# Will this change to a Trainium2 kernel pass its check?

The kernel runs 4 model parts in a row (deberta, fastc, griffin, zamba) on the 8 cores of one Trainium2 chip. It is written with Tile and Bass and kept as a source tree under src/, which a build step joins into one file. The check builds it, runs it in the instruction-level simulator with the race detector on, and compares the outputs with a reference. The source before the change passes.

## The change

~~~diff
--- /dev/null
+++ b/src/common/spread.py
@@ -0,0 +1,11 @@
+from src.common.window import ROWS
+def rows(g, table, pieces, outs, picked, spread_a, spread_d):
+    nc = g.nc
+    for lane, cols, bank, at in pieces:
+        out = g.arena.bank(bank)[0:ROWS, at : at + cols.stop - cols.start]
+        nc.tensor.matmul(out, lhsT=g.c.pick[:, lane, 0:ROWS], rhs=table[:, cols], start=True, stop=True).then_inc(picked, 1)
+    for engine, src, out, count in outs:
+        on, copy, sem = (nc.scalar, nc.scalar.copy, spread_a) if engine == "act" else (nc.vector, nc.vector.tensor_copy, spread_d)
+        on.wait_ge(picked, count)
+        copy(out, src).then_inc(sem, 1)
+
--- a/src/common/stream.py
+++ b/src/common/stream.py
@@ -25,8 +25,12 @@
         load(g, n, g.loads[n], calm)
 def free(g, n, reader):
     reader.then_inc(g.ring.freed[n % TURNS], 1)
-def sent(g, source):
-    g.nc.sync.clobber_nop([g.nc.sync.lower_ap(source)])
+def sent(g, us):
+    sp, issued = g.nc.sync, g.sem.pool[3]
+    with g.tc.tile_critical(name="sent", done={(issued, 1): []}):
+        g.nc.gpsimd.nop().then_inc(issued, 1)
+        sp.wait_ge(issued, 1)
+        sp.nop(cycle_cnt=int(us * 1200))
 def arrived(g, first):
     first.then_inc(g.ring.calm, 1)
 def load(g, n, pieces, calm):
--- a/src/deberta/load.py
+++ b/src/deberta/load.py
@@ -1,9 +1,9 @@
 import concourse.bass as bass
 from src.common import stream, window
 from src.common.arena import BF16, P, WEIGHTS, recut
-from src.common.window import ROWS
+from src.common.consts import LANES
 from src.deberta.config import E, FC, KC
-from src.deberta.plan import B_A, B_DOWN, B_O, B_UP, G_A, W_DOWN, W_O, W_QKV, W_UP
+from src.deberta.plan import B_A, B_DOWN, B_O, B_UP, G_A, W_DOWN, W_O, W_QKV, W_UP, WIDE
 RAW = 3 * E * KC
 def first(g):
     d, act = g.deberta, g.nc.scalar
@@ -32,14 +32,9 @@
         nc.gpsimd.memset(t, 0.0)
     items = [(d.far_b[:], hankel(g, d.far_b, 1, 384 - 384 * odd)), g.c.core()]
     items += [(d.xr[at : at + n, :], w("x")[bass.ds(first, n), :]) for first, n, at in window.pieces(g.c.pid)]
-    items += [(d.flat[lane : lane + 1, :], w(n)[:].unsqueeze(0)) for n, lane in (("b_o", B_O), ("b_down", B_DOWN))]
+    items += [(d.flat[LANES[i] : LANES[i] + 1, :], w(n)[:].unsqueeze(0)) for n, i in {"b_o": B_O, "b_down": B_DOWN, **WIDE}.items()]
     stream.bring(g, "de_small", g.sem.small[7], nc.sync, items)
     stream.feed(g, W_O, W_UP + 2)
-def late(g):
-    d = g.deberta
-    stream.sent(g, d.mixt[:])
-    items = [(d.wide[0:ROWS, i, :], g.ins["deberta_" + n][:].unsqueeze(0).partition_broadcast(ROWS)) for i, n in enumerate(("g_a", "b_a", "g_m", "b_m"))]
-    stream.bring(g, "de_wide", g.sem.small[4], g.nc.sync, items)
 def hankel(g, out, row, first):
     far = g.ins["deberta_pos_bias"]
     view = far[row : row + 1, bass.ds(first, P)] if isinstance(row, int) else far[bass.ds(row, 1), bass.ds(first, P)]
--- a/src/deberta/mix.py
+++ b/src/deberta/mix.py
@@ -1,16 +1,20 @@
-from src.common import clock, norms, stream
+from src.common import clock, norms, spread, stream
 from src.common.window import ROWS
 from src.deberta.config import D, EPS, KC
-from src.deberta.plan import B_A, B_O, G_A, W_O
+from src.deberta.plan import B_A, B_O, G_A, W_O, WIDE
 LEFT, RIGHT = slice(0, 512), slice(512, 768)
 def sums(g):
     return g.arena.bank(0)[0:ROWS, :], g.arena.bank(1)[0:ROWS, 0:256]
 def run(g):
     nc, d, arena = g.nc, g.deberta, g.arena
-    summed, s = g.sem.pe[0], g.sem.norm
+    summed, picked, s = *g.sem.pe[:2], g.sem.norm
+    spread_a, spread_d = g.sem.act[0], g.sem.dve[0]
     left, right = sums(g)
     done = {
         (summed, 2): [d.mixr[:], d.w_o[:], d.flat[:], d.xr[:], g.c.pick[:]],
+        (picked, 8): [],
+        (spread_a, 3): [d.wide[:], *arena.held(2, 4)],
+        (spread_d, 3): [d.wide[:], *arena.held(3, 5, 7)],
         (s.tallied, 4): [d.bn[:]],
         (s.rooted, 1): [g.c.root[:]],
         (s.shifted, 1): [d.mv[:]],
@@ -21,19 +25,31 @@
         (s.fed_a, 2): [d.x1t[:], *arena.held(5)],
     }
     with g.tc.tile_critical(name="de_mix", done=done):
-        add_up(g, (left, right), summed)
+        add_up(g, (left, right), summed, picked, spread_a, spread_d)
         norms.moments(g, 0, ((left, (summed, 1)), (right, (summed, 2))), d.bn, d.mv, EPS)
         norms.centre(g, 0, (("dve", left, d.cen[:, LEFT]), ("act", right, d.cen[:, RIGHT])), d.mv)
         clock.keep(g, 6, 7)
         parts = ((range(0, 4), 4, (s.centred_d, 1), "dve"), (range(4, 6), 5, (s.centred_a, 1), "act"))
         norms.flip(g, 0, d.cen[:], parts, d.x1t, d.cols[:, G_A : G_A + KC], d.cols[:, B_A : B_A + KC])
-def add_up(g, outs, summed):
+def wide(g, picked, spread_a, spread_d):
+    d, arena = g.deberta, g.arena
+    n = [WIDE[v] for v in ("g_a", "b_a", "g_m", "b_m")]
+    pieces = [(n[0], LEFT, 2, 0), (n[1], LEFT, 3, 0), (n[2], LEFT, 4, 0), (n[3], LEFT, 5, 0)]
+    pieces += [(n[i], RIGHT, 2 + 5 * (i // 2), i % 2 * 256) for i in range(4)]
+    bank = lambda b: arena.bank(b)[0:ROWS, :]
+    both = lambda b: bank(b).rearrange("t (i f) -> t i f", i=2)
+    out = lambda i: d.wide[0:ROWS, i, LEFT]
+    spread.rows(g, d.flat, pieces[:4], [("act", bank(2), out(0), 1), ("dve", bank(3), out(1), 2), ("act", bank(4), out(2), 3), ("dve", bank(5), out(3), 4)], picked, spread_a, spread_d)
+    g.nc.tensor.wait_ge(spread_a, 1)
+    spread.rows(g, d.flat, pieces[4:], [("act", both(2), d.wide[0:ROWS, 0:2, RIGHT], 6), ("dve", both(7), d.wide[0:ROWS, 2:4, RIGHT], 8)], picked, spread_a, spread_d)
+def add_up(g, outs, summed, picked, spread_a, spread_d):
     pe, d = g.nc.tensor, g.deberta
     for out, cols in zip(outs, (LEFT, RIGHT)):
         pe.matmul(out, lhsT=g.c.eye[0:ROWS, 0:ROWS], rhs=d.xr[:, cols], start=True, stop=False)
     bias = lambda out, cols: pe.matmul(out, lhsT=g.c.pick[:, B_O, 0:ROWS], rhs=d.flat[:, cols], start=False, stop=cols is RIGHT)
     bias(outs[0], LEFT)
-    clock.keep(g, 6, 24)
+    wide(g, picked, spread_a, spread_d)
+    clock.keep(g, 6, 16)
     for out, cols in zip(outs, (LEFT, RIGHT)):
         for r in range(8):
             last = pe.matmul(out, lhsT=d.mixr[:, r, :], rhs=d.w_o[:, r * D + cols.start : r * D + cols.stop], start=False, stop=cols is LEFT and r == 7)
--- a/src/deberta/plan.py
+++ b/src/deberta/plan.py
@@ -3,6 +3,7 @@
 from src.common.window import LEFT, RIGHT, ROWS
 from src.deberta.config import D, E, FC, KC, T
 B_O, B_DOWN = 0, 1
+WIDE = {"g_a": 2, "b_a": 3, "g_m": 4, "b_m": 5}
 B_Q, B_K, B_V, G_A, B_A, B_UP = 0, 1, 2, 3, 9, 15
 COLS = 39
 W_QKV, W_O, W_UP, W_DOWN = 0, 1, 2, 5
--- a/src/fastc/load.py
+++ b/src/fastc/load.py
@@ -3,8 +3,8 @@
 from src.common.arena import P
 from src.common.consts import LANES
 from src.common.window import OWN, ROWS
-from src.fastc.config import KC, REACH, TAPS
-from src.fastc.plan import COLS, FLAT, NCOLS, TAP
+from src.fastc.config import D, KC, REACH, TAPS
+from src.fastc.plan import COLS, FLAT, NCOLS, TAP, WIDE
 def run(g):
     f = g.fastc
     g.nc.gpsimd.memset(f.flat[:], 0.0)
@@ -16,8 +16,8 @@
         items += [(f.turn[at : at + n, i, :], w(name)[bass.ds(first, n), :]) for i, name in enumerate(("cos", "sin"))]
     stream.bring(g, "fc_small", g.sem.small[8], g.nc.sync, items)
 def late(g):
-    f = g.fastc
-    items = [(f.wide[0:ROWS, i, :], g.ins["fastc_" + n][:].unsqueeze(0).partition_broadcast(ROWS)) for i, n in enumerate(("g_out", "b_out"))]
+    flat = g.deberta.flat
+    items = [(flat[LANES[i] : LANES[i] + 1, 0:D], g.ins["fastc_" + n][:].unsqueeze(0)) for n, i in WIDE.items()]
     stream.bring(g, "fc_wide", g.sem.small[1], g.nc.sync, items)
 def prepare(g):
     nc, f = g.nc, g.fastc
--- a/src/fastc/plan.py
+++ b/src/fastc/plan.py
@@ -7,6 +7,7 @@
 COLS |= {"b_f1up": TAP + TAPS * KC, "b_f2up": TAP + TAPS * KC + FC, "b_pw1": TAP + TAPS * KC + 2 * FC}
 NCOLS = COLS["b_pw1"] + 2 * KC
 FLAT = {n: i for i, n in enumerate(("b_f1down", "b_q", "b_k", "b_v", "b_f2down", "b_o", "b_pw2"))}
+WIDE = {"g_out": 2, "b_out": 3}
 F1_UP, F1_DOWN, W_QKV, W_MID, W_PW2, F2_UP, F2_DOWN = 8, 10, 12, 13, 14, 15, 17
 CONSTS = {
     "rows": (0, [P, P], BF16),
--- a/src/fastc/project.py
+++ b/src/fastc/project.py
@@ -1,10 +1,10 @@
 from concourse import mybir
-from src.common import stream
+from src.common import spread, stream
 from src.common.arena import BF16
 from src.common.window import MINE, ROWS
 from src.fastc.config import D, EPS2, KC, STREAM
 from src.fastc.half import fed, norm, norm_done
-from src.fastc.plan import FLAT, W_PW2, W_QKV
+from src.fastc.plan import FLAT, W_PW2, W_QKV, WIDE
 ALU = mybir.AluOpType
 Q, K, V = range(3)
 def keys(g):
@@ -35,6 +35,7 @@
     made, turned = g.sem.pe[:2]
     filed = g.sem.act[0]
     spun, doubled = g.sem.dve[:2]
+    picked, spread_a = g.sem.pe[2], g.sem.act[1]
     w, w_pw2 = stream.slot(g, W_QKV), stream.slot(g, W_PW2)
     done = {
         (doubled, 1): [w_pw2[:]],
@@ -42,6 +43,8 @@
         (spun, 4): [f.by[:], f.turn[:], *arena.held(2)],
         (turned, 1): [f.qk[:], g.c.eye[:]],
         (filed, 2): [f.qz[:], *arena.held(5)],
+        (picked, 2): [g.deberta.flat[:]],
+        (spread_a, 2): [f.wide[:], *arena.held(0, 4)],
     }
     with g.tc.tile_critical(name="fc_queries", done=done):
         make(g, Q, 2, made, None)
@@ -51,6 +54,9 @@
         for i in range(2):
             lanes = slice(i * 64, i * 64 + 64)
             nc.scalar.copy(f.qz[lanes, i::2, :], out[lanes]).then_inc(filed, 1)
+        pieces = [(i, slice(0, D), bank, 0) for i, bank in zip(WIDE.values(), (0, 4))]
+        outs = [("act", arena.bank(bank)[0:ROWS, :], f.wide[0:ROWS, i, :], i + 1) for i, bank in enumerate((0, 4))]
+        spread.rows(g, g.deberta.flat, pieces, outs, picked, spread_a, None)
         nc.vector.tensor_scalar(w_pw2[:, 0 : KC * D], w_pw2[:, 0 : KC * D], 2.0, None, ALU.mult).then_inc(doubled, 1)
 def make(g, n, bank, made, waits):
     pe, f, w = g.nc.tensor, g.fastc, stream.slot(g, W_QKV)
--- a/src/schedule.py
+++ b/src/schedule.py
@@ -42,11 +42,11 @@
     with Exchange(g.tc, de_sends.heads_outs(g)) as x:
         de_attend.run(g)
         de_sends.heads(g, x)
+    stream.sent(g, 1.0)
     g.c.picks()
     fc_load.clear(g)
     gr_load.clear(g)
     tables.fetch(g, ACT.Gelu_apprx_tanh)
-    de_load.late(g)
     de_mix.run(g)
     stream.feed(g, 5, 11)
     fc_load.prepare(g)
@@ -57,6 +57,7 @@
 def fastc(g):
     fc_half.run(g, 1)
     tables.fetch(g, ACT.Exp)
+    fc_load.late(g)
     za_load.run(g)
     with Exchange(g.tc, fc_sends.keys_outs(g) + de_sends.rows_outs(g)) as x:
         fc_project.keys(g)
@@ -64,9 +65,7 @@
         de_sends.rows(g, x, 2)
     fc_project.queries(g)
     fc_attend.run(g)
-    stream.feed(g, 15, 18, 2)
-    fc_load.late(g)
-    stream.feed(g, 19, 22, 2)
+    stream.feed(g, 15, 22, 2)
     tables.fetch(g, ACT.Sigmoid)
     fc_conv.run(g)
     stream.feed(g, 23, 24)
~~~

## Review

The diff replaces the clobber in stream.sent with a tile_critical named sent, which uses g.sem.pool[3]. What do the lines of src/common/stream.py around sent show about feed, bring and load, and which queues do they use?

~~~text
$ cat -n src/common/stream.py | sed -n '1,70p'
1	from types import SimpleNamespace
2	from src.common.arena import BF16, P, WEIGHTS, recut
3	UNIT = 2048
4	TURNS = 8
5	PLACES = (
6	    (0, 2, ()), (2, 3, ()), (5, 3, ()), (8, 3, ()), (11, 3, ()), (14, 3, ()),
7	    (17, 3, ()), (20, 3, ()), (23, 2, ()), (25, 2, ()), (0, 2, (0,)), (2, 2, (1,)),
8	    (4, 3, (1, 2)), (7, 3, (2, 3)), (10, 1, (3,)), (11, 2, (4,)), (13, 2, (4, 5)), (15, 2, (5,)),
9	    (17, 2, (6,)), (19, 3, (6, 7)), (22, 3, (7, 8)), (0, 3, (10, 11)), (3, 3, (11, 12)), (6, 2, (12, 13)),
10	    (8, 3, (13, 14)), (11, 3, (15, 16)), (14, 3, (16, 17)), (17, 2, (18,)), (19, 2, (19,)), (21, 2, (19, 20)),
11	    (23, 4, (9, 20)), (0, 4, (21, 22)), (4, 2, (22,)), (6, 2, (23,)),
12	)
13	def ring(nc, tc, arena):
14	    put = lambda n, first, units: arena.put(f"load{n}", [P, units * UNIT], BF16, WEIGHTS[0] + first * UNIT * 2)
15	    return SimpleNamespace(
16	        slots=[put(n, first, units) for n, (first, units, _) in enumerate(PLACES)],
17	        landed=[tc.alloc_semaphore(f"landed{i}") for i in range(TURNS)],
18	        freed=[tc.alloc_semaphore(f"freed{i}") for i in range(TURNS)],
19	        calm=tc.alloc_semaphore("calm"),
20	    )
21	def slot(g, n):
22	    return g.ring.slots[n]
23	def feed(g, first, last, calm=0):
24	    for n in range(first, last + 1):
25	        load(g, n, g.loads[n], calm)
26	def free(g, n, reader):
27	    reader.then_inc(g.ring.freed[n % TURNS], 1)
28	def sent(g, source):
29	    g.nc.sync.clobber_nop([g.nc.sync.lower_ap(source)])
30	def arrived(g, first):
31	    first.then_inc(g.ring.calm, 1)
32	def load(g, n, pieces, calm):
33	    sp, tensor = g.nc.sync, slot(g, n)
34	    landed = g.ring.landed[n % TURNS]
35	    with g.tc.tile_critical(name=f"load{n}", done={(landed, 16 * len(pieces)): [tensor[:]]}):
36	        if calm:
37	            sp.wait_ge(g.ring.calm, calm)
38	        for m in PLACES[n][2]:
39	            sp.wait_ge(g.ring.freed[m % TURNS], m // TURNS + 1)
40	        for first, view, *rest in pieces:
41	            lane, step = rest or (0, view.shape[-1])
42	            out = tensor[lane : lane + view.shape[0], first : first + 1]
43	            runs = [[step, view.shape[1]]] if len(view.shape) == 3 else []
44	            sp.dma_start(out=recut(out, [out.ap[0], *runs, [1, view.shape[-1]]]), in_=view).then_inc(landed, 16)
45	def rows(w, lo, hi):
46	    return w[lo * P : hi * P, :].rearrange("(k p) n -> p k n", p=P)
47	def cols(w, at, n):
48	    return w[:, at : at + n].rearrange("(k p) n -> p k n", p=P)
49	def rows_inner(w):
50	    return w[:, :].rearrange("(p k) n -> p k n", p=P)
51	def bring(g, name, sem, queue, items):
52	    done = {(sem, 16 * len(items)): list({out.tensor.name: g.arena.whole(out) for out, _ in items}.values())}
53	    with g.tc.tile_critical(name=name, done=done):
54	        for out, view in items:
55	            queue.dma_start(out=out, in_=view).then_inc(sem, 16)
~~~

Lines 51-55 of stream.py show bring issuing its DMAs in a critical whose done lists just the destination tiles; feed waits on ring.freed. In src/schedule.py, what is the order of sections around the new sent call, de_mix.run and the moved fc_load.late?

~~~text
$ cat -n src/schedule.py | sed -n '1,80p'
1	from concourse import mybir
2	from src.common import stream, tables
3	from src.common.arena import BF16, WORK
4	from src.common.consts import Consts
5	from src.common.exchange import Exchange
6	from src.common.window import OWN
7	from src.deberta import attend as de_attend, ffn as de_ffn, load as de_load, mix as de_mix, plan as de_plan, project as de_project, sends as de_sends
8	from src.fastc import attend as fc_attend, close as fc_close, conv as fc_conv, half as fc_half, load as fc_load, plan as fc_plan, project as fc_project, sends as fc_sends
9	from src.griffin import enter as gr_enter, load as gr_load, mlp as gr_mlp, plan as gr_plan, recur as gr_recur, rows as gr_rows, sends as gr_sends
10	from src.zamba import close as za_close, enter as za_enter, load as za_load, mix as za_mix, plan as za_plan, sends as za_sends
11	ACT = mybir.ActivationFunctionType
12	def place(g):
13	    g.loads = de_plan.loads(g.ins) | fc_plan.loads(g.ins) | gr_plan.loads(g.ins)
14	    shift = lambda plan, by: {n: (at + by, *rest) for n, (at, *rest) in plan.items()}
15	    fc_at = max(de_plan.END, za_plan.END)
16	    gr_at = fc_at + fc_plan.END
17	    work = gr_at + gr_plan.END
18	    lay = lambda name, consts, at, plan: g.arena.lay(name, shift(consts, at) | shift(plan, work), WORK)
19	    g.deberta = lay("de", de_plan.CONSTS, 0, de_plan.WORK)
20	    g.fastc = lay("fc", fc_plan.CONSTS, fc_at, fc_plan.WORK)
21	    g.griffin = lay("gr", gr_plan.CONSTS, gr_at, gr_plan.WORK)
22	    g.zamba = lay("za", za_plan.CONSTS, 0, za_plan.WORK)
23	    dram = lambda name, shape: g.nc.dram_tensor(name, shape, BF16)
24	    g.y_all = [dram("y0_all", [8, OWN, 768]), dram("y1_all", [8, OWN, 512]), dram("y2_all", [512, 8, 128])]
25	def run(g):
26	    place(g)
27	    g.c = Consts(g.nc, g.arena)
28	    g.c.index()
29	    de_load.first(g)
30	    g.c.made()
31	    g.loads |= za_plan.loads(g.ins, g.c.pid)
32	    de_load.slots(g)
33	    de_load.run(g)
34	    deberta(g)
35	    fastc(g)
36	    griffin(g)
37	    zamba(g)
38	def deberta(g):
39	    de_project.run(g)
40	    g.c.turned()
41	    fc_load.run(g)
42	    with Exchange(g.tc, de_sends.heads_outs(g)) as x:
43	        de_attend.run(g)
44	        de_sends.heads(g, x)
45	    g.c.picks()
46	    fc_load.clear(g)
47	    gr_load.clear(g)
48	    tables.fetch(g, ACT.Gelu_apprx_tanh)
49	    de_load.late(g)
50	    de_mix.run(g)
51	    stream.feed(g, 5, 11)
52	    fc_load.prepare(g)
53	    de_ffn.run(g)
54	    stream.feed(g, 12, 14)
55	    gr_load.run(g)
56	    tables.fetch(g, ACT.Silu)
57	def fastc(g):
58	    fc_half.run(g, 1)
59	    tables.fetch(g, ACT.Exp)
60	    za_load.run(g)
61	    with Exchange(g.tc, fc_sends.keys_outs(g) + de_sends.rows_outs(g)) as x:
62	        fc_project.keys(g)
63	        fc_sends.keys(g, x)
64	        de_sends.rows(g, x, 2)
65	    fc_project.queries(g)
66	    fc_attend.run(g)
67	    stream.feed(g, 15, 18, 2)
68	    fc_load.late(g)
69	    stream.feed(g, 19, 22, 2)
70	    tables.fetch(g, ACT.Sigmoid)
71	    fc_conv.run(g)
72	    stream.feed(g, 23, 24)
73	    fc_half.run(g, 2)
74	    stream.feed(g, 25, 27)
75	def griffin(g):
76	    gr_load.prepare(g)
77	    tables.fetch(g, ACT.Gelu_apprx_tanh)
78	    with Exchange(g.tc, gr_sends.u_outs(g) + fc_sends.rows_outs(g)) as x:
79	        fc_close.run(g)
80	        gr_enter.scale(g)
~~~

From the diff, tiles wide and flat, their bank claims and the semaphores of g.sem are at issue: which lines of src/ name wide, flat, sem.pool or pick?

~~~text
$ grep -rnE '\.wide|\.flat\b|"flat"|"wide"|sem\.pool|c\.pick|LANES|def picks|"pick"' src
src/griffin/recur.py:8:LANES = (BLOCK, TAIL_AT)
src/griffin/recur.py:16:        (made, 6): [r.us0[:], r.us1[:], r.w_gate[:], r.w_gate_tail[:], r.flat[:], g.c.ones[:], *arena.held(7)],
src/griffin/recur.py:50:                last = pe.matmul(out, lhsT=r.flat[:, 0:SIDE_BY_SIDE], rhs=g.c.ones[:, 0 : 3 * OWN], start=False, stop=True)
src/griffin/recur.py:69:    for i, lanes in enumerate(LANES):
src/griffin/recur.py:80:    for i, lanes in enumerate(LANES):
src/griffin/recur.py:84:    for i, lanes in enumerate(LANES):
src/griffin/rows.py:15:    rooted = g.sem.pool[0]
src/griffin/rows.py:20:        (summed, 2): [r.mixr[:], r.tail_mixr[:], r.x[:], r.flat[:], g.c.pick[:], *(t[:] for t in w)],
src/griffin/rows.py:67:        first = pe.matmul(out, lhsT=g.c.pick[:, 0, 0:OWN], rhs=r.flat[:, SIDE_BY_SIDE + h * 512 : SIDE_BY_SIDE + (h + 1) * 512], start=True, stop=False)
src/griffin/plan.py:16:    "flat": (640, [P, SIDE_BY_SIDE + D], BF16),
src/griffin/enter.py:12:    turned, squared, shrunk, gained, rooted = g.sem.pe[0], g.sem.act[0], *g.sem.dve[:2], g.sem.pool[0]
src/griffin/load.py:9:    for t in (r.rows, r.flat, r.w_gate_tail):
src/griffin/load.py:22:    items += [(cut(r.flat, 0, at), own(n)[:, :, CUT:]) for n, at in (("b_r", slice(0, TAIL)), ("b_i", TAIL_AT))]
src/griffin/load.py:23:    items += [(r.flat[0:1, SIDE_BY_SIDE:], w("b_o")[:].unsqueeze(0))]
src/deberta/mix.py:13:        (summed, 2): [d.mixr[:], d.w_o[:], d.flat[:], d.xr[:], g.c.pick[:]],
src/deberta/mix.py:34:    bias = lambda out, cols: pe.matmul(out, lhsT=g.c.pick[:, B_O, 0:ROWS], rhs=d.flat[:, cols], start=False, stop=cols is RIGHT)
src/deberta/project.py:14:    packed = g.sem.pool[0]
src/deberta/plan.py:14:    "flat": (5280, [P, D], BF16),
src/deberta/plan.py:15:    "wide": (6816, [P, 4, D], BF16),
src/deberta/ffn.py:20:        (summed, 1): [g.c.ones[:], d.hid[:], d.hi[:], d.lo[:], d.flat[:], g.c.pick[:], g.c.eye[:], *(w[:] for w in d.w_down)],
src/deberta/ffn.py:24:        (shaped, 4): [d.y[:], d.res[:], d.mv[:], d.wide[:], *arena.held(0)],
src/deberta/ffn.py:37:            last = pe.matmul(out, lhsT=g.c.pick[:, B_DOWN, 0:ROWS], rhs=d.flat[:, cols], start=False, stop=True)
src/deberta/ffn.py:46:        dve.scalar_tensor_tensor(d.res[:, cols], out, mean, d.wide[0:ROWS, 0, cols], ALU.subtract, ALU.mult).then_inc(kept, 1)
src/deberta/ffn.py:48:    dve.scalar_tensor_tensor(d.res[:], d.res[:], root, d.wide[0:ROWS, 1, :], ALU.mult, ALU.add).then_inc(kept, 1)
src/deberta/ffn.py:57:        dve.scalar_tensor_tensor(d.res[:, cols], out, mean, d.wide[0:ROWS, 2, cols], ALU.subtract, ALU.mult).then_inc(shaped, 1)
src/deberta/ffn.py:61:        dve.scalar_tensor_tensor(d.y[:, cols], d.res[:, cols], root, d.wide[0:ROWS, 3, cols], ALU.mult, ALU.add).then_inc(shaped, 1)
src/deberta/attend.py:14:    scaled = g.sem.pool[0]
src/deberta/load.py:31:    for t in (d.ka[E:P, :], d.kb[0:E, :], d.mixt[:], d.flat[:]):
src/deberta/load.py:35:    items += [(d.flat[lane : lane + 1, :], w(n)[:].unsqueeze(0)) for n, lane in (("b_o", B_O), ("b_down", B_DOWN))]
src/deberta/load.py:41:    items = [(d.wide[0:ROWS, i, :], g.ins["deberta_" + n][:].unsqueeze(0).partition_broadcast(ROWS)) for i, n in enumerate(("g_a", "b_a", "g_m", "b_m"))]
src/schedule.py:45:    g.c.picks()
src/schedule.py:101:        gr_mlp.wide(g, 0)
src/schedule.py:108:        gr_mlp.wide(g, 1)
src/common/consts.py:7:LANES = (0, 1, 2, 3, 4, 32, 33)
src/common/consts.py:25:        self.pick = put("pick", [P, len(LANES), P])
src/common/consts.py:46:    def picks(self):
src/common/consts.py:49:            lane = LANES[first]
src/fastc/close.py:13:        (shaped, 2): [f.y[:], f.t[:], f.mv[:], f.wide[:], *g.arena.held(STREAM)],
src/fastc/close.py:18:        dve.scalar_tensor_tensor(f.t[:], total, mean, f.wide[0:ROWS, 0, :], ALU.subtract, ALU.mult).then_inc(shaped, 1)
src/fastc/close.py:21:        dve.scalar_tensor_tensor(f.y[:], f.t[:], root, f.wide[0:ROWS, 1, :], ALU.mult, ALU.add).then_inc(shaped, 1)
(62 lines in all)
~~~

De flat lies at offset 5280 and wide at 6816, zamba is placed from 0 over deberta, and pick has seven lanes. Which partitions does each pick lane select in src/common/consts.py?

~~~text
$ cat -n src/common/consts.py | sed -n '1,70p'
1	import concourse.bass as bass
2	import numpy as np
3	from src.common.arena import BF16, CONSTS, F32, P
4	from src.common.window import LEFT, OWN, POSITIONS, ROWS
5	EDGE = 0
6	TABLE = ROWS
7	LANES = (0, 1, 2, 3, 4, 32, 33)
8	def core_table():
9	    t = np.zeros((8, TABLE), np.float32)
10	    for c in range(8):
11	        for i in range(ROWS):
12	            t[c, EDGE + i] = 0 <= OWN * c - LEFT + i < POSITIONS
13	    return t
14	class Consts:
15	    def __init__(self, nc, arena):
16	        self.nc = nc
17	        put = lambda name, shape, dtype=BF16: arena.place(CONSTS, name, shape, dtype)
18	        flip = np.eye(P, dtype=np.float32)
19	        eye, self.flipped = nc.inline_tensor(flip, name="eye_c"), nc.inline_tensor(flip[::-1].copy(), name="anti_c")
20	        self.eye32, self.anti32 = put("eye32", [P, P], F32), put("anti32", [P, P], F32)
21	        nc.scalar.dma_start(out=self.eye32[:], in_=eye[:, :])
22	        self.eye, self.anti, self.eye2 = (put(name, [P, P]) for name in ("eye", "anti", "eye2"))
23	        self.ones = put("ones", [P, 512])
24	        nc.gpsimd.memset(self.ones[:], 1.0)
25	        self.pick = put("pick", [P, len(LANES), P])
26	        self.warm = put("warm", [1, 1], F32)
27	        self.twice = put("twice", [P, 1], F32)
28	        self.root = put("root", [P, 1], F32)
29	        self.table = put("table", [P, TABLE], F32)
30	    def index(self):
31	        nc = self.nc
32	        self.pid, self.pid_of = nc.sync.partition_id(), {nc.vector: nc.vector.partition_id(), nc.gpsimd: nc.gpsimd.partition_id()}
33	    def made(self):
34	        nc = self.nc
35	        nc.scalar.dma_start(out=self.anti32[:], in_=self.flipped[:, :])
36	        nc.vector.tensor_copy(self.eye[:], self.eye32[:])
37	        nc.gpsimd.memset(self.warm[:], 0.0)
38	        nc.gpsimd.memset(self.twice[:], 1.0)
39	        nc.gpsimd.memset(self.twice[32:64, :], 2.0)
40	        nc.gpsimd.memset(self.root[:], -0.5)
41	    def core(self):
42	        core = self.nc.inline_tensor(core_table(), name="core_c")
43	        return self.table[:], core[bass.ds(self.pid, 1), :].partition_broadcast(P)
44	    def turned(self):
45	        self.nc.gpsimd.tensor_copy(self.anti[:], self.anti32[:])
46	    def picks(self):
47	        dve = self.nc.vector
48	        for first, count in ((0, 5), (5, 2)):
49	            lane = LANES[first]
50	            rows = self.eye[:, lane : lane + count].unsqueeze(2).to_broadcast([P, count, P])
51	            dve.tensor_copy(self.pick[:, first : first + count, :], rows)
52	        dve.tensor_scalar_mul(self.eye2[:], self.eye[:], 2.0)
~~~

From the schedule, zamba lies at offset 0 with deberta and za_load.run follows the moved fc_load.late. Which offsets do the tiles of the plans occupy, and do zamba tiles lie over bytes 5280 to 6816 of deberta flat?

~~~text
$ grep -rnE '^    "[a-z0-9_]+": \([0-9A-Z]|^(END|CONSTS|WORK|NCOLS|COLS) ' src
src/griffin/plan.py:7:NCOLS = 23
src/griffin/plan.py:9:CONSTS = {
src/griffin/plan.py:10:    "rows": (0, [P, P], BF16),
src/griffin/plan.py:11:    "cols": (256, [P, NCOLS], F32),
src/griffin/plan.py:12:    "half": (352, [P, 2], F32),
src/griffin/plan.py:13:    "decay": (384, [P, 3], F32),
src/griffin/plan.py:14:    "by_chunk": (416, [P, 2 + TAPS, CHUNKS], BF16),
src/griffin/plan.py:15:    "bias": (544, [P, 2, CHUNKS], F32),
src/griffin/plan.py:16:    "flat": (640, [P, SIDE_BY_SIDE + D], BF16),
src/griffin/plan.py:18:END = 2912
src/griffin/plan.py:19:WORK = {
src/griffin/plan.py:20:    "hs": (0, [ROWS, IN], BF16),
src/griffin/plan.py:21:    "ss": (1792, [ROWS, 4], F32),
src/griffin/plan.py:22:    "x": (1856, [OWN, IN], BF16),
src/griffin/plan.py:23:    "mixr": (2880, [P, CUT, OWN], BF16),
src/griffin/plan.py:24:    "tail_mixr": (3776, [P, CHUNKS - CUT, OWN], BF16),
src/griffin/plan.py:25:    "sq2": (4160, [OWN, 2, IN], F32),
src/griffin/plan.py:26:    "xh": (8256, [OWN, 2, D], BF16),
src/griffin/plan.py:27:    "hst": (8256, [P, 2, KI, ROWS], BF16),
src/griffin/plan.py:28:    "u": (9984, [P, CHUNKS, ROWS], BF16),
src/griffin/plan.py:29:    "uc0": (12160, [P, 4, OWN_ROWS], BF16),
src/griffin/plan.py:30:    "uc1": (12928, [P, 6, OWN_ROWS], BF16),
src/griffin/plan.py:31:    "u_block": (4160, [P, CUT, OWN_ROWS], BF16),
src/griffin/plan.py:32:    "u_tail": (5504, [P, CHUNKS - CUT, OWN_ROWS], BF16),
src/griffin/plan.py:33:    "side_block": (6080, [P, CUT, OWN_ROWS], BF16),
src/griffin/plan.py:34:    "side_tail": (7424, [P, CHUNKS - CUT, OWN_ROWS], BF16),
src/griffin/plan.py:35:    "ht": (12352, [P, KD, OWN], BF16),
src/griffin/plan.py:36:    "xt": (13376, [P, KD, OWN], BF16),
src/griffin/plan.py:37:    "act": (14848, [P, 2, 256], BF16),
src/griffin/plan.py:38:    "hid0": (15872, [P, KF, 256], BF16),
src/griffin/plan.py:39:    "hid1": (17408, [P, KF, 256], BF16),
src/griffin/plan.py:40:    "us0": (15872, [P, 8, 4 * OWN_ROWS], BF16),
src/griffin/plan.py:41:    "us1": (22016, [P, 8, 6 * OWN_ROWS], BF16),
src/griffin/plan.py:42:    "hs2": (20992, [P, 8, KD * OWN], BF16),
src/griffin/plan.py:43:    "u_own": (31232, [SIDE_BY_SIDE, 8, OWN_ROWS], BF16),
src/griffin/plan.py:44:    "tail_u": (32768, [SIDE_BY_SIDE, 8, OWN_ROWS], BF16),
src/griffin/plan.py:45:    "side_own": (34304, [SIDE_BY_SIDE, 8, OWN_ROWS], BF16),
src/griffin/plan.py:46:    "tail_side": (35840, [SIDE_BY_SIDE, 8, OWN_ROWS], BF16),
src/griffin/plan.py:47:    "mix": (37440, [P, T], BF16),
src/griffin/plan.py:48:    "tail_mix": (38464, [SIDE_BY_SIDE, T], BF16),
(180 lines in all)
~~~

From the import of norms in mix.py and the unchanged moments, centre and flip calls: which banks, semaphores and counts do these functions of src/common/norms.py use?

~~~text
$ cat -n src/common/norms.py | sed -n '1,75p'
1	from concourse import mybir
2	ACT, ALU = mybir.ActivationFunctionType, mybir.AluOpType
3	MEAN, VAR, ROOT, SHIFT = range(4)
4	def moments(g, n, pieces, bn, mv, eps):
5	    dve, pool, s, cuts = g.nc.vector, g.nc.gpsimd, g.sem.norm, len(pieces)
6	    first = n * (cuts + 2)
7	    for i, (piece, ready) in enumerate(pieces):
8	        if ready:
9	            dve.wait_ge(*ready)
10	        dve.bn_stats(bn[:, i, :], piece).then_inc(s.tallied, 1)
11	    dve.wait_ge(s.tallied, first + cuts)
12	    dve.bn_aggr(mv[:, MEAN : VAR + 1], bn[:, 0:cuts, :]).then_inc(s.tallied, 1)
13	    dve.wait_ge(s.tallied, first + cuts + 1)
14	    dve.tensor_scalar(mv[:, VAR : VAR + 1], mv[:, VAR : VAR + 1], eps, None, ALU.add).then_inc(s.tallied, 1)
15	    pool.wait_ge(s.tallied, first + cuts + 2)
16	    pool.tensor_tensor(mv[:, ROOT : ROOT + 1], mv[:, VAR : VAR + 1], g.c.root[0 : mv.shape[0], :], ALU.pow).then_inc(s.rooted, 1)
17	def centre(g, n, parts, mv):
18	    dve, act, s = g.nc.vector, g.nc.scalar, g.sem.norm
19	    dve.wait_ge(s.rooted, n + 1)
20	    if any(engine == "act" for engine, _, _ in parts):
21	        dve.tensor_scalar(mv[:, SHIFT : SHIFT + 1], mv[:, MEAN : MEAN + 1], mv[:, ROOT : ROOT + 1], -1.0, ALU.mult, ALU.mult).then_inc(s.shifted, 1)
22	        act.wait_ge(s.shifted, n + 1)
23	    for engine, v, out in parts:
24	        if engine == "dve":
25	            dve.tensor_scalar(out, v, mv[:, MEAN : MEAN + 1], mv[:, ROOT : ROOT + 1], ALU.subtract, ALU.mult).then_inc(s.centred_d, 1)
26	        else:
27	            act.activation(out, v, ACT.Identity, scale=mv[:, ROOT : ROOT + 1], bias=mv[:, SHIFT : SHIFT + 1]).then_inc(s.centred_a, 1)
28	def flip(g, n, rows, parts, out, gain, bias, func=ACT.Identity):
29	    pe, dve, act, s, count = g.nc.tensor, g.nc.vector, g.nc.scalar, g.sem.norm, rows.shape[0]
30	    for i, (blocks, bank, (ready, value), engine) in enumerate(parts):
31	        pe.wait_ge(ready, value)
32	        turned = [g.arena.bank(bank, rows.dtype)[:, j * 128 : j * 128 + count] for j in range(len(blocks))]
33	        for k, block in zip(blocks, turned):
34	            last = pe.transpose(block, rows[:, k * 128 : (k + 1) * 128], g.c.eye[0:count, 0:count])
35	        last.then_inc(s.flipped, 1)
36	        on = dve if engine == "dve" else act
37	        on.wait_ge(s.flipped, n * len(parts) + i + 1)
38	        for k, block in zip(blocks, turned):
39	            by, add = gain[:, k : k + 1], bias[:, k : k + 1]
40	            if engine == "dve":
41	                dve.tensor_scalar(out[:, k, :], block, by, add, ALU.mult, ALU.add).then_inc(s.fed_d, 1)
42	            else:
43	                act.activation(out[:, k, :], block, func, scale=by, bias=add).then_inc(s.fed_a, 1)
~~~

Lines 28-43 of norms.py: the tensor engine waits for the ready pair of a part, then transposes into its bank; bank 4 waits (centred_d, 1), which lines 23-25 raise on the vector engine. Open hazards: (a) bank 4 read by the new act copy, (b) bank 5 read by the dve copy, (c) zamba tiles over flat, (d) pool[3] reuse, (e) sync order. Does anything in the old mix.py make the tensor engine or vector engine wait for act?

~~~text
$ cat -n src/deberta/mix.py | sed -n '1,45p'
1	from src.common import clock, norms, stream
2	from src.common.window import ROWS
3	from src.deberta.config import D, EPS, KC
4	from src.deberta.plan import B_A, B_O, G_A, W_O
5	LEFT, RIGHT = slice(0, 512), slice(512, 768)
6	def sums(g):
7	    return g.arena.bank(0)[0:ROWS, :], g.arena.bank(1)[0:ROWS, 0:256]
8	def run(g):
9	    nc, d, arena = g.nc, g.deberta, g.arena
10	    summed, s = g.sem.pe[0], g.sem.norm
11	    left, right = sums(g)
12	    done = {
13	        (summed, 2): [d.mixr[:], d.w_o[:], d.flat[:], d.xr[:], g.c.pick[:]],
14	        (s.tallied, 4): [d.bn[:]],
15	        (s.rooted, 1): [g.c.root[:]],
16	        (s.shifted, 1): [d.mv[:]],
17	        (s.centred_d, 1): arena.held(0),
18	        (s.centred_a, 1): arena.held(0),
19	        (s.flipped, 2): [d.cen[:], g.c.eye[:], g.c.ones[:], *arena.held(6)],
20	        (s.fed_d, 4): [d.x1t[:], d.cols[:], *arena.held(4)],
21	        (s.fed_a, 2): [d.x1t[:], *arena.held(5)],
22	    }
23	    with g.tc.tile_critical(name="de_mix", done=done):
24	        add_up(g, (left, right), summed)
25	        norms.moments(g, 0, ((left, (summed, 1)), (right, (summed, 2))), d.bn, d.mv, EPS)
26	        norms.centre(g, 0, (("dve", left, d.cen[:, LEFT]), ("act", right, d.cen[:, RIGHT])), d.mv)
27	        clock.keep(g, 6, 7)
28	        parts = ((range(0, 4), 4, (s.centred_d, 1), "dve"), (range(4, 6), 5, (s.centred_a, 1), "act"))
29	        norms.flip(g, 0, d.cen[:], parts, d.x1t, d.cols[:, G_A : G_A + KC], d.cols[:, B_A : B_A + KC])
30	def add_up(g, outs, summed):
31	    pe, d = g.nc.tensor, g.deberta
32	    for out, cols in zip(outs, (LEFT, RIGHT)):
33	        pe.matmul(out, lhsT=g.c.eye[0:ROWS, 0:ROWS], rhs=d.xr[:, cols], start=True, stop=False)
34	    bias = lambda out, cols: pe.matmul(out, lhsT=g.c.pick[:, B_O, 0:ROWS], rhs=d.flat[:, cols], start=False, stop=cols is RIGHT)
35	    bias(outs[0], LEFT)
36	    clock.keep(g, 6, 24)
37	    for out, cols in zip(outs, (LEFT, RIGHT)):
38	        for r in range(8):
39	            last = pe.matmul(out, lhsT=d.mixr[:, r, :], rhs=d.w_o[:, r * D + cols.start : r * D + cols.stop], start=False, stop=cols is LEFT and r == 7)
40	            if cols is LEFT and r == 0:
41	                stream.arrived(g, last)
42	        if cols is LEFT:
43	            last.then_inc(summed, 1)
44	    stream.free(g, W_O, last)
45	    bias(outs[1], RIGHT).then_inc(summed, 1)
~~~

From clock.keep(g, 6, 7) between centre and flip in the diff: does src/common/clock.py hold a wait on any engine, or a bank choice that would order the act copy of bank 4 before the transposes?

~~~text
$ grep -rnE . src/common/clock.py
1:def keep(g, bank, count):
2:    for _ in range(count):
3:        last = g.nc.tensor.matmul(g.arena.bank(bank), lhsT=g.c.ones[:, 0:128], rhs=g.c.ones[:], start=True, stop=True)
4:    return last
~~~

For hazard (c), the earlier listing was cut before the zamba plan. Which offsets do the zamba tiles of src/zamba/plan.py take, and does one lie over bytes 5280 to 6816?

~~~text
$ grep -rnE '\(-?[0-9]+, \[|^END|^CONSTS|^WORK|^[A-Z]' src/zamba/plan.py
5:G_A, G_O, TAP = 0, 16, 20
6:U_COLS = 1024
7:NCOLS = TAP + TAPS * BLOCKS
8:W_Z, W_U, W_O = 28, 30, 32
9:CONSTS = {
10:    "rows": (0, [64, P], BF16),
11:    "cols": (256, [P, NCOLS], F32),
12:    "skip": (448, [P, HEADS], BF16),
13:    "head": (480, [HEADS, 2], BF16),
14:    "rate": (512, [HEADS, 2], F32),
15:    "raw_dt": (544, [P, 2 * K, HEADS], BF16),
16:    "w_dt": (672, [P, K, HEADS], BF16),
17:    "tri": (736, [P, P], F32),
18:    "ones": (1248, [P, P], F32),
19:    "sel": (1760, [HEADS, HEADS, P], F32),
20:    "one": (3808, [HEADS, T], F32),
21:    "taps": (4832, [P, BLOCKS, TAPS, P], BF16),
23:END = 10976
24:WORK = {
25:    "scale": (0, [P, T], F32),
26:    "sq": (1024, [P, T], F32),
27:    "sums": (2048, [P, 2], F32),
28:    "all_sums": (2080, [P, 8, 2], F32),
29:    "root": (2144, [P, 2], F32),
30:    "diag": (2176, [P, 2, P], F32),
31:    "dt": (3200, [HEADS, 2, T], F32),
32:    "step": (5248, [HEADS, T], F32),
33:    "by": (6272, [P, 2, 2, HEADS], F32),
34:    "link": (6336, [P, T + 128], F32),
35:    "fade": (7872, [P, HEADS, T + 128], F32),
36:    "w": (14016, [P, 2, T + 128], BF16),
37:    "v": (15552, [P, HEADS, 2, P], BF16),
38:    "m": (18944, [P, 2, T], F32),
39:    "sq2": (20992, [P, HEADS, T], BF16),
40:    "mg0": (23040, [P, T], BF16),
41:    "mg1": (23552, [P, T], BF16),
42:    "mg2": (24064, [P, T], BF16),
43:    "mg3": (24576, [P, T], BF16),
44:    "x": (25088, [P, 2, COLS], BF16),
45:    "y0": (26112, [P, COLS], BF16),
(54 lines in all)
~~~

Whether the bank 4 case is reported turns on how the detector in lib/concourse orders accesses: by semaphore edges, or by simulated time. Which files there name a race detector, vector clocks or happens-before?

~~~text
$ grep -rnE 'happens.before|vector.clock|race.detect|RaceDetect|detect_race' lib/concourse
(library or docs, not printed)
~~~

The zamba plan puts taps at 4832 and END at 10976, so taps lie over deberta flat (5280 to 6816); clock.keep holds no wait, and the old mix.py holds no wait of the tensor engine for act except those of norms.py. The detector is in race_detector.pyi. Which lines of src/zamba/load.py write taps, and in run or later?

~~~text
$ grep -rnE . src/zamba/load.py
1:import concourse.bass as bass
2:import numpy as np
3:from concourse import mybir
4:from src.common import stream, vectors
5:from src.common.arena import P
6:from src.common.stream import rows
7:from src.zamba.config import BLOCKS, GET, HEADS, K, PUT, TAPS, V
8:from src.zamba.plan import G_A, G_O, NCOLS, TAP, U_COLS, W_U, W_Z
9:ACT, ALU = mybir.ActivationFunctionType, mybir.AluOpType
10:def run(g):
11:    z, pid = g.zamba, g.c.pid
12:    w = lambda n: g.ins["zamba_" + n]
13:    items = [(z.rows[at : at + k, :], w(n)[:].rearrange("(k p) -> k p", p=P)) for at, n, k in ((G_A, "g_a", 2 * K), (G_O, "g_o", HEADS))]
14:    val = w("taps")[:, bass.ds(pid * 512, 512)].rearrange("j (b p) -> b j p", p=P)
15:    items += [(z.rows[TAP + 4 * b : TAP + 4 * b + TAPS, :], val[b]) for b in range(HEADS)]
16:    for e, b in enumerate((PUT, GET)):
17:        items += [(z.rows[TAP + 4 * b : TAP + 4 * b + TAPS, :], w("taps")[:, bass.ds(pid // 4 * P + (V + 256 * e), P)])]
18:    items += [(z.skip[:], w("skip")[:].unsqueeze(0).partition_broadcast(P))]
19:    items += [(z.head[:, i : i + 1], w(n)[:].unsqueeze(1)) for i, n in enumerate(("dt_bias", "a_log"))]
20:    items += [(z.tri[:], g.nc.inline_tensor(np.triu(np.ones((P, P), np.float32)), name="tri_c")[:, :])]
21:    items += [(z.raw_dt[:], rows(w("w_dt"), 0, 2 * K))]
22:    stream.bring(g, "za_small", g.sem.small[3], g.nc.sync, items)
23:def prepare(g):
24:    nc, z = g.nc, g.zamba
25:    dve, act = nc.vector, nc.scalar
26:    turned, raised = g.sem.pe[0], g.sem.act[0]
27:    listed, tapped, rated, joined = g.sem.dve[:4]
28:    cleared = g.sem.pool[0]
29:    done = {
30:        (turned, 1): [z.rows[:], g.c.eye[:]],
31:        (listed, 1): [z.cols[:], *g.arena.held(6)],
32:        (raised, 1): [],
33:        (tapped, BLOCKS * TAPS): [z.taps[:]],
34:        (rated, 3): [z.rate[:], z.head[:], z.sel[:], g.c.eye32[:]],
35:        (joined, 3): [z.raw_dt[:], z.w_dt[:], z.cols[:]],
36:        (cleared, 2): [z.ones[:], z.one[:]],
37:    }
38:    with g.tc.tile_critical(name="za_prepare", done=done):
39:        for t in (z.ones, z.one):
40:            nc.gpsimd.memset(t[:], 1.0).then_inc(cleared, 1)
(77 lines in all)
~~~

The search pointed to lib/concourse/race_detector.pyi, lines 2 to 241, as the stub of the detector. Does the stub order accesses by clocks carried through semaphores, or by simulated time, which decides the bank 4 hazard?

~~~text
$ cat -n lib/concourse/race_detector.pyi | sed -n '112,185p'
(library or docs, not printed)
~~~

Lines 10-22 of src/zamba/load.py do not write taps; line 33 lists it for prepare, whose position was not read. The stub shows that the detector keeps clocks of what an engine knows, so order comes likely from semaphores and not from simulated time. Will the check report the read of bank 4 by act against the transposes of the tensor engine?

## Verdict

1. The change fills deberta wide inside de_mix by matmuls into banks 2, 3, 4, 5 and 7, copied out by act and the vector engine. Before, DMAs did it and bank 4 was untouched in de_mix before flip.
2. Bank 2 is reused after spread_a 1, raised by its copy: closed.
3. Bank 4: act reads it in its second copy, spread_a 2. In src/common/norms.py line 31 the tensor engine waits for (centred_d, 1), then line 34 transposes into bank 4. Line 25 raises centred_d on the vector engine, which line 19 makes wait for rooted; rooted comes from gpsimd after tallied (lines 15-16), tallied from the vector engine. None of these waits for the act copy of bank 4. The tensor engine itself waits for spread_a 1. clock.keep has no wait. The transposes are not ordered after the read of bank 4.
4. Bank 5: the vector engine reads it before the shift on line 21; act waits for that (line 22), and the tensor engine waits for centred_a: likely closed by the order of the vector engine.
5. flat (5280 to 6816) lies under zamba taps (from 4832). za_load.run does not write taps; the position of prepare stayed open.
6. pool[3] in sent, the order of sync, and the banks of fc_queries stayed open.
7. The risk that weighs most is step 3. The detector keeps clocks per engine, so the early finish of the copy in time likely does not help: data race.

Forecast: data race.

## The check

~~~text
tile_stack_deberta_fastc_griffin_zamba.py: 48 modules, 2469 lines
E   concourse.bass_interp.WorkerRaceCondition: Worker process crashed during simulation: 1 (exit code 1), 2 (exit code 1), 3 (exit code 1), 4 (exit code 1), 5 (exit code 1), 6 (exit code 1), 7 (exit code 1), 8 (exit code 1)
E   Worker 1 raised bass_rust.PsumBankConflict: PSUM bank conflict (core 0): PE WRITE(bank4) and the earlier Activation READ(bank4) both use PSUM bank 4, partitions 0-31, and nothing orders them: the earlier instruction is Activation instruction #36 and engine PE is only synchronized with Activation instructions through #35. Two engines may not access one 2048-byte PSUM bank within the same 32-partition quadrant at the same time, reads included and whether or not their bytes overlap (here partitions 0-107 on Activation and 0-127 on PE): the bank is one single-ported RAM per partition and the hardware does not arbitrate. On trn2 the NEFF runs to completion and NRT reports TRAINIUM_NC_ERROR_TYPE_PSUM_COLLISION (NRT_EXEC_COMPLETED_WITH_ERR, code 1004), a colliding read can return corrupted data and a colliding Activation or DVE write is mostly dropped; measured for every pairing of a PE write, an Activation read or write and a DVE read or write in one block, clean across quadrants and across banks. Order the two with a semaphore wait, or put them on different banks. (neuron-cc's schedul
E   Prior Instruction I-991 : ACT TensorCopy wait:S[act1]>=13 out=[dt.bfloat16@timed_kernel/de_wide_135_set+1536:[[3072, 108], [1, 512]]] in=[dt.float32@bank4_set:[[512, 108], [1, 512]]]  update:S[act0]++1 layer=timed_kernel
E   Current Instruction I-1059 :  PE Matmult wait:S[centred_d]>=1 out=[dt.bfloat16@bank4_set:[[1024, 128], [1, 108]]] in=[dt.bfloat16@timed_kernel/eye_292_set:[[128, 108], [1, 108]], dt.bfloat16@timed_kernel/de_cen_149_set:[[768, 108], [1, 128]]] start_tensor_calc=True stop_tensor_calc=True is_transpose=True tile_size=(128, 128) tile_position=(0, 0)  layer=timed_kernel
E   Prior READ AP: PhysicalAccessPattern(ap=[[512, 108], [1, 512]], offset=0, dtype=dt.float32, dynamic_ap_info=None, memref='bank4', memsetref='bank4_set', shape_register=None, bass_ap=None)
E   Current WRITE AP: PhysicalAccessPattern(ap=[[1024, 128], [1, 108]], offset=0, dtype=dt.bfloat16, dynamic_ap_info=None, memref='bank4', memsetref='bank4_set', shape_register=None, bass_ap=None)
E   Prior Instruction Traceback:
E     File "test_sim_stack_deberta_fastc_griffin_zamba.py", line 1161, in test_tile_stack_deberta_fastc_griffin_zamba
E       _rtest()
E     File "test_sim_stack_deberta_fastc_griffin_zamba.py", line 867, in test_tile_stack_deberta_fastc_griffin_zamba
E       _ret = tile_stack_deberta_fastc_griffin_zamba_kernel(tc, ins, outs)
E     File "src/main.py:26, in tile_stack_deberta_fastc_griffin_zamba_kernel
E       schedule__run(g)
E     File "src/schedule.py:34, in schedule__run
E       schedule__deberta(g)
E     File "src/schedule.py:50, in schedule__deberta
E       deberta_mix__run(g)
E     File "src/deberta/mix.py:28, in deberta_mix__run
E       deberta_mix__add_up(g, (left, right), summed, picked, spread_a, spread_d)
E     File "src/deberta/mix.py:51, in deberta_mix__add_up
E       deberta_mix__wide(g, picked, spread_a, spread_d)
E     File "src/deberta/mix.py:42, in deberta_mix__wide
E       common_spread__rows(g, d.flat, pieces[:4], [("act", bank(2), out(0), 1), ("dve", bank(3), out(1), 2), ("act", bank(4), out(2), 3), ("dve", bank(5), out(3), 4)], picked, spread_a, spread_d)
E     File "src/common/spread.py:10, in common_spread__rows
E       copy(out, src).then_inc(sem, 1)
E   Current Instruction Traceback:
E     File "test_sim_stack_deberta_fastc_griffin_zamba.py", line 1161, in test_tile_stack_deberta_fastc_griffin_zamba
E       _rtest()
E     File "test_sim_stack_deberta_fastc_griffin_zamba.py", line 867, in test_tile_stack_deberta_fastc_griffin_zamba
E       _ret = tile_stack_deberta_fastc_griffin_zamba_kernel(tc, ins, outs)
E     File "src/main.py:26, in tile_stack_deberta_fastc_griffin_zamba_kernel
E       schedule__run(g)
E     File "src/schedule.py:34, in schedule__run
E       schedule__deberta(g)
E     File "src/schedule.py:50, in schedule__deberta
E       deberta_mix__run(g)
E     File "src/deberta/mix.py:33, in deberta_mix__run
E       common_norms__flip(g, 0, d.cen[:], parts, d.x1t, d.cols[:, deberta_plan__G_A : deberta_plan__G_A + deberta_config__KC], d.cols[:, deberta_plan__B_A : deberta_plan__B_A + deberta_config__KC])
E     File "src/common/norms.py:34, in common_norms__flip
E       last = pe.transpose(block, rows[:, k * 128 : (k + 1) * 128], g.c.eye[0:count, 0:count])
E   (The other workers' errors are in this exception's `raised`, and on stderr.)
1 failed
~~~

## Finding the cause

The check answered the question with yes: it reports a PSUM bank conflict on bank 4, act instruction 36 against the transpose at norms.py:34. Does a wait of the tensor engine for the second act copy, placed before norms.flip in src/deberta/mix.py, cure it and let the check go on?

The message names PSUM bank 4: the act copy I-991 of spread.py:10, called by deberta/mix.py:42, reads it, and the transpose I-1059 of norms.py:34 writes it with the wait centred_d >= 1 alone. The act copies raise spread_a to 1 for bank 2 and to 2 for bank 4. The tensor engine waits for spread_a 1 before the second group of pieces, so it knows act through instruction 35 and not 36. centred_d is raised by the vector engine (norms.py:25), which waits for rooted, from gpsimd after tallied; none of these passes through the act copy of bank 4. The line of the change that set it off is the entry ("act", bank(4), out(2), 3) in wide, whose bank 4 is copied by act. A wait for spread_a 2 before flip orders the two.

~~~diff
--- a/src/deberta/mix.py
+++ b/src/deberta/mix.py
@@ -29,6 +29,7 @@
         norms.moments(g, 0, ((left, (summed, 1)), (right, (summed, 2))), d.bn, d.mv, EPS)
         norms.centre(g, 0, (("dve", left, d.cen[:, LEFT]), ("act", right, d.cen[:, RIGHT])), d.mv)
         clock.keep(g, 6, 7)
+        nc.tensor.wait_ge(spread_a, 2)
         parts = ((range(0, 4), 4, (s.centred_d, 1), "dve"), (range(4, 6), 5, (s.centred_a, 1), "act"))
         norms.flip(g, 0, d.cen[:], parts, d.x1t, d.cols[:, G_A : G_A + KC], d.cols[:, B_A : B_A + KC])
 def wide(g, picked, spread_a, spread_d):
~~~

The conflict on bank 4 should go away. Bank 5 is likely ordered through shifted and centred_a. The check likely passes, though the banks of fc_queries, pool[3] in sent and the place of za_prepare against flat were not read to the end.

~~~text
tile_stack_deberta_fastc_griffin_zamba.py: 48 modules, 2470 lines
Relative error of output 0 in the simulator: 3.128e-03
Relative error of output 1 in the simulator: 4.646e-03
Relative error of output 2 in the simulator: 7.251e-03
Relative error of output 3 in the simulator: 8.437e-03
1 passed
~~~

## Why

In src/deberta/mix.py the changed de_mix lets act copy bank 4 into d.wide, which raises spread_a to 2. Before flip's transposes into bank 4 the tensor engine had waited for the first act copy alone (spread_a 1) and for (centred_d, 1). The vector engine raises centred_d after rooted and tallied, and none of these waits for the bank 4 copy. The first check reported PsumBankConflict: the transpose of src/common/norms.py:34 against act instruction 36, with act known through 35. Adding nc.tensor.wait_ge(spread_a, 2) before flip was the only edit, and the check passed.

To carry away: the wait on (centred_d, 1) before flip's bank 4 transposes sufficed while act did not read bank 4 in de_mix, failed once an act copy read it, and held again together with a tensor engine wait for spread_a 2.

Read before the verdict: src/common/stream.py:1-70, src/schedule.py:1-80, src/common/consts.py:1-70, src/common/norms.py:1-75, src/deberta/mix.py:1-45, lib/concourse/race_detector.pyi:112-185.
